# Will this change to a Trainium2 kernel pass its check?

The kernel runs 3 model parts in a row (sdxl, openelm, qwen317) on the 8 cores of one Trainium2 chip. It is written with Tile and Bass and kept as a source tree under src/, which a build step joins into one file. The check builds it, runs it in the instruction-level simulator with the race detector on, and compares the outputs with a reference. The source before the change passes.

## The change

~~~diff
--- a/src/common/consts.py
+++ b/src/common/consts.py
@@ -11,19 +11,22 @@
     return out.reshape(P, 4 * P)
 def copy(k, out, in_, engine=None):
     return lambda: (engine or k.nc.sync).dma_start(out=out, in_=in_)
-def early(k):
+def early(k, eps):
     nc = k.nc
-    k.ident, k.minus_half, k.zeros, k.ones = (k.tile(n) for n in ("ident", "minus_half", "zeros", "ones"))
+    k.ident, k.minus_half, k.zeros, k.ones, k.ones32, k.eps_row = (k.tile(n) for n in ("ident", "minus_half", "zeros", "ones", "ones32", "eps_row"))
     make_identity(nc, k.ident[:])
     nc.gpsimd.memset(k.minus_half[:], -0.5)
     nc.gpsimd.memset(k.zeros[:], 0.0)
     nc.gpsimd.memset(k.ones[0:1, :], 1.0)
+    nc.gpsimd.memset(k.ones32[0:1, :], 1.0)
+    nc.gpsimd.memset(k.eps_row[0:1, 0:1], 0.0)
+    nc.gpsimd.memset(k.eps_row[0:1, 1:2], eps)
     view = lambda t: t[0:64, 0:64].rearrange("p (h q r) -> p h q r", h=2, r=2)
     nc.gpsimd.tensor_copy(k.tile("regroup")[0:64, :].rearrange("p (h r q) -> p h q r", h=2, r=2), view(k.ident))
 def late(k):
     nc = k.nc
     sums, k.spread = k.tile("group_sums"), k.tile("spread")
-    table = nc.inline_tensor(np.stack([same_row(64), same_row(32)], axis=1).reshape(P, 2 * P), name="group_sums_table")
+    table = nc.inline_tensor(np.stack([same_row(64) / 2, same_row(32)], axis=1).reshape(P, 2 * P), name="group_sums_table")
     k.sums = {64: sums[:, 0, :], 32: sums[:, 1, :]}
     moves = nc.inline_tensor(spread(), name="spread_table")
     flat = lambda t: t[:].rearrange("p g q -> p (g q)")
--- a/src/common/norms.py
+++ b/src/common/norms.py
@@ -6,17 +6,20 @@
 def rstd_of(k, out, var, eps):
     k.nc.gpsimd.tensor_scalar_add(out, var, eps)
     k.nc.gpsimd.tensor_tensor(out=out, in0=out, in1=k.minus_half[:], op=ALU.pow)
-def layer_norm_pair(k, out, x, eps, tag, meanwhile=None):
+def layer_norm_pair(k, outs, xs, eps, tag, early=None, meanwhile=None):
     nc, s = k.nc, k.tile(f"{tag}_small")
-    raw, mv, avg, d, rstd = s[:, 0:12].rearrange("p (a b) -> p a b", b=6), s[:, 12:14], s[:, 14:16], s[:, 16:17], s[:, 17:18]
-    stats(nc, mv, [x[:, c, :] for c in range(2)], raw)
+    raw, mv, d, rstd = s[:, 0:12].rearrange("p (a b) -> p a b", b=6), s[:, 12:14], s[:, 16:17], s[:, 17:18]
+    stats(nc, mv, xs, raw)
     ps = k.bank("stat", [128, 2])
-    nc.tensor.matmul(ps[:], k.sums[64], mv, start=True, stop=True)
-    nc.vector.tensor_scalar(out=avg, in0=ps[:], scalar1=0.5, scalar2=None, op0=ALU.mult)
-    nc.vector.tensor_sub(d, mv[:, 0:1], avg[:, 0:1])
-    nc.vector.scalar_tensor_tensor(out=d, in0=d, scalar=d, in1=avg[:, 1:2], op0=ALU.mult, op1=ALU.add)
-    rstd_of(k, rstd, d, eps)
-    nc.vector.tensor_scalar(out=out, in0=x, scalar1=avg[:, 0:1], scalar2=rstd, op0=ALU.subtract, op1=ALU.mult)
+    nc.tensor.matmul(ps[:], k.ones32[0:1, :], k.eps_row[0:1, :], start=True, stop=False)
+    if early:
+        early()
+    nc.tensor.matmul(ps[:], k.sums[64], mv, start=False, stop=True)
+    nc.vector.tensor_sub(d, mv[:, 0:1], ps[:, 0:1])
+    nc.vector.scalar_tensor_tensor(out=d, in0=d, scalar=d, in1=ps[:, 1:2], op0=ALU.mult, op1=ALU.add)
+    nc.gpsimd.tensor_tensor(out=rstd, in0=d, in1=k.minus_half[:], op=ALU.pow)
+    for out, x in zip(outs, xs):
+        nc.vector.tensor_scalar(out=out, in0=x, scalar1=ps[:, 0:1], scalar2=rstd, op0=ALU.subtract, op1=ALU.mult)
     if meanwhile:
         meanwhile()
 def rms_split(k, out, x, eps, width, parts, tag, gain=None, meanwhile=None):
--- a/src/common/rows.py
+++ b/src/common/rows.py
@@ -1,18 +1,21 @@
 from src.common.core import BF16, P
 from src.common.vectors import bias_row
-def pair(ap):
-    return ap.rearrange("p (c n) -> p c n", c=2)
-def project(k, ps, steps, lhs, w, width, bias=None, more=False):
+def halves(ap):
+    n = ap.shape[-1] // 2
+    return [ap[:, 0:n], ap[:, n : 2 * n]]
+def project(k, outs, steps, lhs, w, width, bias=None, more=None, between=None):
     half, steps = width // 2, list(steps)
     if bias:
         row = bias_row(k, bias)
         steps.insert(0, (k.ones[0:1, 0:64], [row[:, j * width : (j + 1) * width] for j in range(2)]))
-    for i, n in enumerate(steps):
-        left, right = n if bias and i == 0 else (lhs(n), [w(n, j) for j in range(2)])
-        for c in range(2):
+    for c, ps in enumerate(outs):
+        if c and between:
+            between()
+        for i, n in enumerate(steps):
+            left, right = n if bias and i == 0 else (lhs(n), [w(n, j) for j in range(2)])
             for j in range(2):
-                out, rhs = ps[64 * j : 64 * j + 64, c, :], right[j][:, c * half : (c + 1) * half]
-                k.nc.tensor.matmul(out, left, rhs, start=i == 0 and not more == "rest", stop=i == len(steps) - 1 and more != "first")
+                rhs = right[j][:, c * half : (c + 1) * half]
+                k.nc.tensor.matmul(ps[64 * j : 64 * j + 64, :], left, rhs, start=i == 0 and more != "rest", stop=i == len(steps) - 1 and more != "first")
 def turned(k, columns):
     ps = k.bank("tr", [P, len(columns), P], BF16)
     for m, src in enumerate(columns):
--- a/src/schedule.py
+++ b/src/schedule.py
@@ -17,6 +17,7 @@
 from src.qwen317 import load as q_load
 from src.qwen317 import plan as q_plan
 from src.sdxl import ckv, crossattn, ffn, ln1, load, oproj, qkv, selfattn
+from src.sdxl import config as cfg
 from src.sdxl.plan import REGIONS
 LOADS = [
     "s_wk", "s_wv", "s_wq", "s_mem", "s_wckv", *[f"s_wo{g}" for g in range(4)],
@@ -35,7 +36,7 @@
     k.pid, k.pool_pid = k.nc.sync.partition_id(), k.nc.gpsimd.partition_id()
     load.x_tiles(k)
     load.columns(k)
-    consts.early(k)
+    consts.early(k, cfg.EPS)
     qkv.prepare(k)
     k.exchange.open(["s_kv_peer", "s_mix_all", "s_ckv_all"], held=2)
     o_load.halves(k)
@@ -50,7 +51,7 @@
     warm(k, 16)
     ln1.run(k)
     at(k, "s_qkv")
-    k.arena.set_banks(tr=(0, 1), mm=(2, 3, 4, 5), acc=(6, 7), stat=(7,), row=(2, 4), warm=(6,))
+    k.arena.set_banks(tr=(0, 1), mm=(2, 3, 4, 5), acc=(6, 7), stat=(7,), row=(2, 3, 4, 5), wide_row=(2, 4), tr3=(0, 1, 6), warm=(6,))
     qkv.run(k)
     resume(k, "s_attn")
     selfattn.attend(k)
@@ -59,7 +60,7 @@
     x1 = oproj.begin(k)
     o_load.rope(k)
     o_load.mask(k)
-    warm(k, 5)
+    warm(k, 11)
     at(k, "s_oproj")
     oproj.self_out(k, x1)
     k.exchange.open(["s_h3T_all1", "s_h3T_all0", "s_part_all1"], held=2)
--- a/src/sdxl/crossattn.py
+++ b/src/sdxl/crossattn.py
@@ -3,20 +3,19 @@
 from src.common.rows import project, tiles, transposed
 from src.sdxl import ckv
 from src.sdxl import config as cfg
-from src.sdxl.oproj import rows_bank
+from src.sdxl.oproj import ORDER, row_banks
 def queries(k):
-    nc, h2T, qc, ps = k.nc, k.tile("s_h2T"), k.tile("s_qc"), rows_bank(k)
+    nc, h2T, qc, outs = k.nc, k.tile("s_h2T"), k.tile("s_qc"), row_banks(k)
     ckv.flatten(k)
-    steps = [(j, m) for j in range(2) for m in range(5)]
-    project(k, ps, steps, lambda n: h2T[:, n[1], 64 * n[0] : 64 * n[0] + 64], lambda n, j: k.tile(f"s_wcq{n[0]}")[:, n[1], j * cfg.SPLIT : (j + 1) * cfg.SPLIT], cfg.SPLIT)
-    nc.scalar.activation(qc[:, 0:320], ps[:, 0, :], ACT.Copy, scale=cfg.SCALE)
-    nc.vector.tensor_scalar_mul(qc[:, 320:640], ps[:, 1, :], cfg.SCALE)
-    ckv.turn(k, 0)
+    weight = lambda n, j: k.tile(f"s_wcq{n[0]}")[:, n[1], j * cfg.SPLIT : (j + 1) * cfg.SPLIT]
+    project(k, outs, ORDER, lambda n: h2T[:, n[1], 64 * n[0] : 64 * n[0] + 64], weight, cfg.SPLIT, between=lambda: ckv.turn(k, 0))
+    nc.vector.tensor_scalar_mul(qc[:, 0:320], outs[0], cfg.SCALE)
+    nc.vector.tensor_scalar_mul(qc[:, 320:640], outs[1], cfg.SCALE)
+    ckv.turn(k, 1)
     transposed(k, k.tile("s_qcT"), tiles(qc, 5))
-    ckv.turn(k, 1)
 def scores(k, s):
     nc, qcT, kcT, pc, cmax = k.nc, k.tile("s_qcT"), k.tile("s_kcT"), k.tile("s_Pc"), k.tile("s_cmax")
-    view = k.bank("row", [P, 2, 512])[:].rearrange("p a (m q) -> p (a m) q", q=P)
+    view = k.bank("wide_row", [P, 2, 512])[:].rearrange("p a (m q) -> p (a m) q", q=P)
     for m in range(5):
         for j in range(2):
             rows, cols = slice(64 * s, 64 * s + 64), slice(64 * j, 64 * j + 64)
@@ -43,10 +42,11 @@
 def attend(k):
     scores(k, 0)
     scores(k, 1)
-    warm(k, 5)
+    warm(k, 7)
     turn(k, 0)
     turn(k, 1)
     mix(k, 0)
     mix(k, 1)
+    warm(k, 3)
     transposed(k, k.tile("s_mixcT"), tiles(k.tile("s_mixc"), 5))
 
--- a/src/sdxl/ffn.py
+++ b/src/sdxl/ffn.py
@@ -3,7 +3,7 @@
 from src.common.linear import chain
 from src.common.norms import layer_norm_pair
 from src.common.order import warm
-from src.common.rows import tiles, turned
+from src.common.rows import halves, tiles, turned
 from src.common.vectors import bias_row, column
 from src.sdxl import config as cfg
 def prepare(k):
@@ -12,7 +12,7 @@
         k.nc.gpsimd.tensor_copy(out, column(k, name).rearrange("p (j m) -> p m j", m=5))
 def norm_and_gather(k):
     x2, h3 = k.tile("s_x2"), k.tile("s_h3")
-    layer_norm_pair(k, h3[:], x2[:].rearrange("p (c n) -> p c n", c=2), cfg.EPS, "s_ln3", meanwhile=lambda: warm(k, 8))
+    layer_norm_pair(k, halves(h3), halves(x2), cfg.EPS, "s_ln3", lambda: warm(k, 3), lambda: warm(k, 6))
     turn = turned(k, tiles(h3, 5))[:].rearrange("p m (j h r q) -> p (m j) h r q", j=2, h=2, r=2)
     wide, tmp = k.tile("s_gb_m"), k.tile("s_ln3_t")
     view = lambda ap: ap.rearrange("p k (h q) -> p k h q", h=2)
--- a/src/sdxl/oproj.py
+++ b/src/sdxl/oproj.py
@@ -1,42 +1,41 @@
 from src.common.core import BF16, P
+from src.common.norms import layer_norm_pair
 from src.common.order import warm
-from src.common.rows import affine, by_tile, pair, project, tiles, turned
+from src.common.rows import affine, by_tile, halves, project, tiles, turned
 from src.common.vectors import column
-from src.common.norms import layer_norm_pair
 from src.sdxl import config as cfg
-def rows_bank(k):
-    return k.bank("row", [P, 2, 512])[:, :, 0:320]
+def row_banks(k):
+    return [k.bank("row", [P, 320])[:] for _ in range(2)]
 def begin(k):
-    ps, x = rows_bank(k), k.tile("s_xown")
+    outs, x = row_banks(k), k.tile("s_xown")
     own = lambda n, j: x[0:64, j * cfg.SPLIT : (j + 1) * cfg.SPLIT]
-    project(k, ps, [0], lambda n: k.tile("regroup")[0:64, :], own, cfg.SPLIT, bias="sdxl_b_o", more="first")
-    return ps
-def self_out(k, out):
+    project(k, outs, [0], lambda n: k.tile("regroup")[0:64, :], own, cfg.SPLIT, bias="sdxl_b_o", more="first")
+    return outs
+def self_out(k, outs):
     nc, got, mix, x1 = k.nc, k.tile("s_mix_all"), k.tile("s_mixO"), k.tile("s_x1")
-    ps = k.bank("tr", [P, 3, 256], BF16)
     for kt in range(3):
-        rows = 128 if kt < 2 else 64
+        rows, ps = 128 if kt < 2 else 64, k.bank("tr3", [P, 256], BF16)
         for r in range(8):
-            src = got[0:32, r, kt * P : kt * P + rows]
-            nc.tensor.transpose(ps[:rows, kt, 32 * r : 32 * r + 32], src, k.ident[0:32, 0:32])
-        k.copy("vav"[kt], mix[:rows, kt, :], ps[:rows, kt, :])
+            nc.tensor.transpose(ps[:rows, 32 * r : 32 * r + 32], got[0:32, r, kt * P : kt * P + rows], k.ident[0:32, 0:32])
+        k.copy("vav"[kt], mix[:rows, kt, :], ps[:rows, :])
     rows = lambda n: 128 if n[0] < 2 else 64
     lhs = lambda n: mix[: rows(n), n[0], 64 * n[1] : 64 * n[1] + 64]
     weight = lambda n, j: k.tile(f"s_wo{n[1]}")[: rows(n), n[0], j * cfg.SPLIT : (j + 1) * cfg.SPLIT]
-    project(k, out, [(kt, g) for g in range(4) for kt in range(3)], lhs, weight, cfg.SPLIT, more="rest")
+    project(k, outs, [(kt, g) for g in range(4) for kt in range(3)], lhs, weight, cfg.SPLIT, more="rest")
     h2, h2T = k.tile("s_h2"), k.tile("s_h2T")
-    layer_norm_pair(k, pair(h2[:]), out, cfg.EPS, "s_ln2", meanwhile=lambda: warm(k, 8))
-    nc.scalar.copy(pair(x1[:]), out)
+    layer_norm_pair(k, halves(h2), outs, cfg.EPS, "s_ln2", lambda: warm(k, 3), lambda: warm(k, 6))
+    for out, ps in zip(halves(x1), outs):
+        nc.scalar.copy(out, ps)
     view, tmp = (lambda t: t[:].rearrange("p m (j i) -> p m j i", j=2)), k.tile("s_ln2_t")
     gain, bias = (by_tile(column(k, f"sdxl_{n}_c"), 5, 64) for n in "gb")
-    for lo, hi in ((0, 3), (3, 5)):
+    for lo, hi in ((0, 2), (2, 5)):
         ps, part = turned(k, tiles(h2, 5)[lo:hi]), slice(lo, hi)
         affine(k, view(h2T)[:, part], view(ps), gain[:, part], bias[:, part], view(tmp)[:, part])
 def cross_out(k):
-    mT = k.tile("s_mixcT")
-    steps = [(j, m) for j in range(2) for m in range(5)]
-    out = rows_bank(k)
+    mT, outs = k.tile("s_mixcT"), row_banks(k)
     weight = lambda n, j: k.tile(f"s_wco{n[0]}")[:, n[1], j * cfg.SPLIT : (j + 1) * cfg.SPLIT]
-    project(k, out, steps, lambda n: mT[:, n[1], 64 * n[0] : 64 * n[0] + 64], weight, cfg.SPLIT, bias="sdxl_b_co")
-    k.nc.vector.tensor_add(pair(k.tile("s_x2")[:]), out, pair(k.tile("s_x1")[:]))
+    project(k, outs, ORDER, lambda n: mT[:, n[1], 64 * n[0] : 64 * n[0] + 64], weight, cfg.SPLIT, bias="sdxl_b_co")
+    for out, ps, x in zip(halves(k.tile("s_x2")), outs, halves(k.tile("s_x1"))):
+        k.nc.vector.tensor_add(out, ps, x)
+ORDER = [(j, m) for m in range(5) for j in range(2)]
 
--- a/src/sdxl/plan.py
+++ b/src/sdxl/plan.py
@@ -8,6 +8,8 @@
     region("zeros", [512], BF16, "start", "end"),
     region("minus_half", [1], F32, "start", "end"),
     region("ones", [128], BF16, "start", "q_in"),
+    region("ones32", [128], F32, "start", "s_ln3"),
+    region("eps_row", [2], F32, "start", "s_ln3"),
     region("regroup", [64], BF16, "start", "s_oproj"),
     region("vector_rows", [128], BF16, "start", "s_ckv"),
     region("vectors", [66], F32, "s_attn", "q_in"),
~~~

## Review

The diff replaces two-bank row tiles by single banks, adds the bank names wide_row and tr3, and renumbers row in set_banks in src/schedule.py. Which lines of src/ define set_banks and bank, and which lines request a bank under each name?

~~~text
$ grep -rnE 'set_banks|\.bank\(|def bank|rows_bank|row_banks|layer_norm_pair|project\(|pair\(' src
src/sdxl/selfattn.py:10:    nc, banks = k.nc, [k.bank("mm", [P, 512]) for _ in range(2)]
src/sdxl/selfattn.py:22:    p, pT, ps = k.tile(f"s_P{u % 4}"), k.tile(f"s_PT{u % 4}"), k.bank("tr", [P, 4, P], BF16)
src/sdxl/selfattn.py:42:    outs = [k.bank("acc", [P, 5, 65]) for _ in range(2)]
src/sdxl/ckv.py:7:        ps = k.bank("tr", [P, 4, P], BF16)
src/sdxl/ckv.py:12:def project(k):
src/sdxl/ckv.py:14:    ps = k.bank("mm", [P, 2, cfg.CK])
src/sdxl/ckv.py:28:    ps, lo = k.bank("tr", [P, 5, P], BF16), 5 * half
src/sdxl/crossattn.py:6:from src.sdxl.oproj import rows_bank
src/sdxl/crossattn.py:8:    nc, h2T, qc, ps = k.nc, k.tile("s_h2T"), k.tile("s_qc"), rows_bank(k)
src/sdxl/crossattn.py:11:    project(k, ps, steps, lambda n: h2T[:, n[1], 64 * n[0] : 64 * n[0] + 64], lambda n, j: k.tile(f"s_wcq{n[0]}")[:, n[1], j * cfg.SPLIT : (j + 1) * cfg.SPLIT], cfg.SPLIT)
src/sdxl/crossattn.py:19:    view = k.bank("row", [P, 2, 512])[:].rearrange("p a (m q) -> p (a m) q", q=P)
src/sdxl/crossattn.py:29:    nc, pc, pcT, tr = k.nc, k.tile("s_Pc"), k.tile("s_PcT"), k.bank("tr", [P, 5, P], BF16)
src/sdxl/crossattn.py:34:    nc, pcT, V, ps = k.nc, k.tile("s_PcT"), k.tile("s_Vc"), k.bank("acc", [P, 5, 65])
src/sdxl/ffn.py:4:from src.common.norms import layer_norm_pair
src/sdxl/ffn.py:15:    layer_norm_pair(k, h3[:], x2[:].rearrange("p (c n) -> p c n", c=2), cfg.EPS, "s_ln3", meanwhile=lambda: warm(k, 8))
src/sdxl/ffn.py:41:    ps, x2, row = k.bank(group, [P, cfg.QUARTER]), k.tile("s_x2"), bias_row(k, "sdxl_b_down")
src/sdxl/qkv.py:16:        ps = k.bank("mm", [P, 256])
src/sdxl/qkv.py:24:        ps = k.bank("mm", [P, cfg.GROUP_COLS])
src/sdxl/ln1.py:17:        ps = k.bank("tr", [P, 256], BF16)
src/sdxl/oproj.py:5:from src.common.norms import layer_norm_pair
src/sdxl/oproj.py:7:def rows_bank(k):
src/sdxl/oproj.py:8:    return k.bank("row", [P, 2, 512])[:, :, 0:320]
src/sdxl/oproj.py:10:    ps, x = rows_bank(k), k.tile("s_xown")
src/sdxl/oproj.py:12:    project(k, ps, [0], lambda n: k.tile("regroup")[0:64, :], own, cfg.SPLIT, bias="sdxl_b_o", more="first")
src/sdxl/oproj.py:16:    ps = k.bank("tr", [P, 3, 256], BF16)
src/sdxl/oproj.py:26:    project(k, out, [(kt, g) for g in range(4) for kt in range(3)], lhs, weight, cfg.SPLIT, more="rest")
src/sdxl/oproj.py:28:    layer_norm_pair(k, pair(h2[:]), out, cfg.EPS, "s_ln2", meanwhile=lambda: warm(k, 8))
src/sdxl/oproj.py:29:    nc.scalar.copy(pair(x1[:]), out)
src/sdxl/oproj.py:38:    out = rows_bank(k)
src/sdxl/oproj.py:40:    project(k, out, steps, lambda n: mT[:, n[1], 64 * n[0] : 64 * n[0] + 64], weight, cfg.SPLIT, bias="sdxl_b_co")
src/sdxl/oproj.py:41:    k.nc.vector.tensor_add(pair(k.tile("s_x2")[:]), out, pair(k.tile("s_x1")[:]))
src/qwen317/ffn.py:15:    ps = [k.bank("mm", [P, 512]) for _ in range(4)]
src/qwen317/ffn.py:23:    ps = k.bank("wide", [P, cfg.PIECE])
src/schedule.py:47:    k.arena.set_banks(tr=(0, 1, 6, 7), warm=(5,))
src/schedule.py:53:    k.arena.set_banks(tr=(0, 1), mm=(2, 3, 4, 5), acc=(6, 7), stat=(7,), row=(2, 4), warm=(6,))
src/schedule.py:58:    ckv.project(k)
src/schedule.py:76:    k.arena.set_banks(tr=(0, 1), mm=(4, 5, 2, 3), wide=(6,), stat=(7,), warm=(7,))
src/schedule.py:83:    k.arena.set_banks(tr=(0, 1), mm=(2, 3, 6), bg=(4, 5), wide=(6, 3), acc=(7,), stat=(7,), warm=(7,))
src/schedule.py:100:    o_attn.project(k)
src/schedule.py:122:    k.arena.set_banks(tr=(0, 1), mm=(2, 3, 6, 7), bg=(4, 5), wide=(0, 1), warm=(4,))
(66 lines in all)
~~~

The list shows requests under row, tr, acc, mm and wide, and set_banks calls at lines 47, 53, 76, 83 and 122 of src/schedule.py; the definitions were cut off. From those calls: in which order do begin, self_out, the cross-attention parts, ln3 and the warm calls run, and which rotation holds for each?

~~~text
$ cat -n src/schedule.py | sed -n '20,99p'
20	from src.sdxl.plan import REGIONS
21	LOADS = [
22	    "s_wk", "s_wv", "s_wq", "s_mem", "s_wckv", *[f"s_wo{g}" for g in range(4)],
23	    *[f"s_w{n}{j}" for n in ("cq", "co", "gate", "up") for j in range(2)], "s_wdown",
24	    "o_wq0", "o_wq1", "o_wkv", "o_wo0", "o_wo1", *[f"o_w{n}{c}" for n in ("gate", "up", "down") for c in range(2)],
25	    *[f"q_w{n}{j}" for n in ("gate", "up") for j in range(6)], "q_wdown0", "q_wdown1",
26	]
27	LAST = ["s_y_all0", "o_y_all0", "o_y_all1", "q_y_all"]
28	def at(k, stage):
29	    k.arena.now = AT[stage]
30	    k.stream.pump()
31	def resume(k, stage):
32	    k.stream.gate(k.exchange.sent)
33	    at(k, stage)
34	def sdxl(k):
35	    k.pid, k.pool_pid = k.nc.sync.partition_id(), k.nc.gpsimd.partition_id()
36	    load.x_tiles(k)
37	    load.columns(k)
38	    consts.early(k)
39	    qkv.prepare(k)
40	    k.exchange.open(["s_kv_peer", "s_mix_all", "s_ckv_all"], held=2)
41	    o_load.halves(k)
42	    small = vectors.load(k) + load.own_rows(k) + consts.late(k) + q_load.row_weights(k)
43	    k.later = o_load.rope_inputs(k) + o_load.mask_inputs(k) + o_load.gains(k)
44	    k.nc.gpsimd.tensor_copy(k.tile("s_cols32")[:], k.tile("s_cols")[:])
45	    k.stream.pump(until="s_wq")
46	    k.stream.small = small
47	    k.arena.set_banks(tr=(0, 1, 6, 7), warm=(5,))
48	    at(k, "s_ln1")
49	    k.stream.flush()
50	    warm(k, 16)
51	    ln1.run(k)
52	    at(k, "s_qkv")
53	    k.arena.set_banks(tr=(0, 1), mm=(2, 3, 4, 5), acc=(6, 7), stat=(7,), row=(2, 4), warm=(6,))
54	    qkv.run(k)
55	    resume(k, "s_attn")
56	    selfattn.attend(k)
57	    resume(k, "s_ckv")
58	    ckv.project(k)
59	    x1 = oproj.begin(k)
60	    o_load.rope(k)
61	    o_load.mask(k)
62	    warm(k, 5)
63	    at(k, "s_oproj")
64	    oproj.self_out(k, x1)
65	    k.exchange.open(["s_h3T_all1", "s_h3T_all0", "s_part_all1"], held=2)
66	    at(k, "s_cq")
67	    ffn.prepare(k)
68	    crossattn.queries(k)
69	    at(k, "s_cattn")
70	    crossattn.attend(k)
71	    at(k, "s_co")
72	    oproj.cross_out(k)
73	    at(k, "s_ln3")
74	    ffn.norm_and_gather(k)
75	    resume(k, "s_ffn1")
76	    k.arena.set_banks(tr=(0, 1), mm=(4, 5, 2, 3), wide=(6,), stat=(7,), warm=(7,))
77	    y1 = ffn.begin(k, 1, "wide")
78	    warm(k, 12)
79	    run(ffn.hidden(k, 1, "mm"))
80	    run(ffn.down(k, 1, "mm"))
81	    ffn.send_parts(k, 1)
82	    resume(k, "s_red1")
83	    k.arena.set_banks(tr=(0, 1), mm=(2, 3, 6), bg=(4, 5), wide=(6, 3), acc=(7,), stat=(7,), warm=(7,))
84	    k.filler.add(ffn.background(k, 0, "bg"))
85	    k.filler.take(4)
86	    ffn.reduce(k, 1, y1)
87	def openelm(k):
88	    k.exchange.open(["o_kvT_all", "o_h2T_all"], held=2)
89	    at(k, "o_in")
90	    k.nc.gpsimd.memset(k.tile("o_V")[:, :, :, 64:65], 1.0)
91	    o_inputs.run(k)
92	    at(k, "o_qkv")
93	    o_qkv.run(k)
94	    at(k, "o_kv")
95	    o_qkv.share_kv(k)
96	    resume(k, "o_attn")
97	    k.exchange.zero(["s_y_all1"])
98	    o_attn.attend(k)
99	    at(k, "o_wo")
~~~

The list shows bank requests through k.bank, and set_banks through k.arena, but its 40 lines omit the definitions. From those two names: in which files and lines are set_banks, bank and the warm helper defined?

~~~text
$ grep -rnE 'def (set_banks|bank|warm|at|resume|tile|copy|stats|turned|transposed|affine|by_tile|tiles|bias_row)\b|class ' src/common
src/common/arena.py:7:class Region:
src/common/arena.py:31:class Arena:
src/common/arena.py:38:    def tile(self, name):
src/common/arena.py:41:    def set_banks(self, **groups):
src/common/arena.py:43:    def bank(self, group, shape, dtype=mybir.dt.float32):
src/common/core.py:8:class Core:
src/common/core.py:12:    def tile(self, name):
src/common/core.py:17:    def bank(self, group, shape, dtype=F32):
src/common/core.py:19:    def copy(self, engine, out, in_):
src/common/stream.py:6:class Stream:
src/common/order.py:3:class Filler:
src/common/order.py:17:def warm(k, count, cols=512):
src/common/rows.py:16:def turned(k, columns):
src/common/rows.py:21:def tiles(rows, blocks):
src/common/rows.py:25:def transposed(k, out, columns):
src/common/rows.py:29:def affine(k, out, ps, gain, bias, tmp):
src/common/rows.py:32:def by_tile(column, blocks, *inner):
src/common/consts.py:12:def copy(k, out, in_, engine=None):
src/common/vectors.py:26:def bias_row(k, name):
src/common/exchange.py:5:class Exchange:
src/common/norms.py:2:def stats(nc, out, pieces, small):
~~~

Lines 53 to 75 of src/schedule.py put queries, attend, cross_out and norm_and_gather under the one rotation of line 53; the grep placed set_banks and bank at lines 41 and 43 of src/common/arena.py. How does bank pick a bank and a size, and how is an old tile in that bank released?

~~~text
$ cat -n src/common/arena.py | sed -n '1,70p'
1	from concourse import mybir
2	from src.common.stages import ORDER
3	SBUF_BYTES = 191 * 1024
4	BANKS = 8
5	BANK_BYTES = 2048
6	SIZES = {mybir.dt.float32: 4, mybir.dt.bfloat16: 2}
7	class Region:
8	    def __init__(self, name, shape, dtype, first, last, offset=None):
9	        self.name, self.shape, self.dtype, self.first, self.last, self.offset = name, shape, dtype, first, last, offset
10	        size = SIZES[dtype]
11	        for n in shape[1:]:
12	            size *= n
13	        self.bytes = -(-size // 32) * 32
14	    def meets(self, other):
15	        return self.first <= other.last and other.first <= self.last
16	def pack(regions, capacity=SBUF_BYTES):
17	    placed = [r for r in regions if r.offset is not None]
18	    for r in sorted(regions, key=lambda r: (r.first - r.last - 1) * r.bytes):
19	        if r.offset is not None:
20	            continue
21	        busy = sorted((o.offset, o.offset + o.bytes) for o in placed if o.meets(r))
22	        at = 0
23	        for lo, hi in busy:
24	            if at + r.bytes <= lo:
25	                break
26	            at = max(at, hi)
27	        assert at + r.bytes <= capacity, f"no room for {r.name} ({r.bytes} bytes, stages {r.first} to {r.last}) at {at}"
28	        r.offset = at
29	        placed.append(r)
30	    return {r.name: r for r in regions}
31	class Arena:
32	    def __init__(self, sbuf, psum, regions):
33	        self.sbuf, self.psum, self.regions, self.now, self.serial = sbuf, psum, pack(regions), 0, 0
34	        self.banks, self.turn = {}, {}
35	    def check(self, name):
36	        r = self.regions[name]
37	        assert r.first <= self.now <= r.last, f"{name} is planned for {ORDER[r.first]} to {ORDER[r.last]}, not {ORDER[self.now]}"
38	    def tile(self, name):
39	        r = self.regions[name]
40	        return self.sbuf.tile(list(r.shape), r.dtype, name=name, offset=r.offset)
41	    def set_banks(self, **groups):
42	        self.banks, self.turn = groups, dict.fromkeys(groups, 0)
43	    def bank(self, group, shape, dtype=mybir.dt.float32):
44	        choice = self.banks[group]
45	        first = choice[self.turn[group] % len(choice)]
46	        self.turn[group] += 1
47	        self.serial += 1
48	        return self.psum.tile(list(shape), dtype, name=f"{group}_{self.serial}", offset=first * BANK_BYTES)
~~~

The grep placed warm at line 17 of src/common/order.py. Since the diff adds warm calls between the two accumulating matmuls of layer_norm_pair, into which bank does warm write, and does each call take a fresh tile?

~~~text
$ cat -n src/common/order.py | sed -n '1,40p'
1	from concourse import mybir
2	from src.common.core import P
3	class Filler:
4	    def __init__(self):
5	        self.queue = []
6	    def add(self, work):
7	        self.queue.append(work)
8	    def take(self, units):
9	        while units > 0 and self.queue:
10	            try:
11	                next(self.queue[0])
12	                units -= 1
13	            except StopIteration:
14	                self.queue.pop(0)
15	    def drain(self):
16	        self.take(10**6)
17	def warm(k, count, cols=512):
18	    ps = k.bank("warm", [P, 512])
19	    for _ in range(count):
20	        k.nc.tensor.matmul(ps[:, 0:cols], k.ident[:], k.zeros[:, 0:cols], start=True, stop=True)
21	def after(tc, later, earlier, reason):
22	    info = mybir.DependencyInfo(mybir.DependencyClass.Sync, mybir.DependencyReason.DATA)
23	    tc.add_manual_dep(later, earlier.name, info, reason=reason)
~~~

The diff adds regions only in src/sdxl/plan.py, where ones32 and eps_row end at s_ln3. From that hunk: which regions stand near them, and what are their stages?

~~~text
$ cat -n src/sdxl/plan.py | sed -n '1,80p'
1	from src.common.arena import Region
2	from src.common.core import BF16, F32, P
3	from src.common.stages import AT
4	def region(name, shape, dtype, first, last):
5	    return Region(name, [P, *shape], dtype, AT[first], AT[last])
6	CONSTANTS = [
7	    region("ident", [128], BF16, "start", "end"),
8	    region("zeros", [512], BF16, "start", "end"),
9	    region("minus_half", [1], F32, "start", "end"),
10	    region("ones", [128], BF16, "start", "q_in"),
11	    region("regroup", [64], BF16, "start", "s_oproj"),
12	    region("vector_rows", [128], BF16, "start", "s_ckv"),
13	    region("vectors", [66], F32, "s_attn", "q_in"),
14	    region("bias_rows", [3, 1280], BF16, "start", "q_in"),
15	    region("group_sums", [2, 128], F32, "start", "end"),
16	    region("spread", [4, 128], F32, "start", "q_in"),
17	]
18	SMALL = [
19	    region("s_cols", [2, 10], BF16, "start", "s_qkv"),
20	    region("s_cols32", [2, 10], F32, "start", "s_qkv"),
21	    region("s_xown", [1280], BF16, "start", "s_oproj"),
22	]
23	WEIGHTS = [
24	    *[region(f"s_w{n}", [10, 320], BF16, "start", "s_qkv") for n in "qkv"],
25	    region("s_mem", [2048], BF16, "start", "s_ckv"),
26	    region("s_wckv", [2, 16, 160], BF16, "start", "s_ckv"),
27	    *[region(f"s_wo{g}", [3, 1280], BF16, "s_attn", "s_oproj") for g in range(4)],
28	    *[region(f"s_wcq{j}", [5, 1280], BF16, "s_ckv", "s_cq") for j in range(2)],
29	    *[region(f"s_wco{j}", [5, 1280], BF16, "s_oproj", "s_co") for j in range(2)],
30	    *[region(f"s_w{n}{j}", [5, 640], BF16, "s_oproj", "o_wo") for n in ("gate", "up") for j in range(2)],
31	    region("s_wdown", [5, 1280], BF16, "s_cq", "o_wo"),
32	]
33	WORK = [
34	    *[region(f"s_xt{t}", [1280], BF16, "start", "s_ln1") for t in range(2)],
35	    *[region(f"s_xn{t}", [1280], BF16, "s_ln1", "s_ln1") for t in range(2)],
36	    *[region(f"s_ln1_small{t}", [32], F32, "s_ln1", "s_ln1") for t in range(2)],
37	    region("s_hT", [10, 256], BF16, "s_ln1", "s_qkv"),
38	    region("s_QT", [3, 256], BF16, "s_qkv", "s_attn"),
39	    region("s_kv", [1418], BF16, "start", "s_attn"),
40	    region("s_kv_peer", [1418], BF16, "start", "s_attn"),
41	    *[region(f"s_P{n}", [512], BF16, "s_attn", "s_attn") for n in range(4)],
42	    *[region(f"s_PT{n}", [4, 128], BF16, "s_attn", "s_attn") for n in range(4)],
43	    region("s_nmax", [10], F32, "s_attn", "s_attn"),
44	    region("s_rec", [10], F32, "s_attn", "s_attn"),
45	    region("s_mix", [2, 320], BF16, "s_attn", "s_oproj"),
46	    region("s_mix_all", [8, 320], BF16, "start", "s_oproj"),
47	    region("s_mixO", [3, 256], BF16, "s_oproj", "s_oproj"),
48	    region("s_memT", [16, 128], BF16, "s_attn", "s_ckv"),
49	    region("s_ckv", [2, 160], BF16, "s_ckv", "s_cq"),
50	    region("s_ckv_all", [8, 2, 160], BF16, "start", "s_cattn"),
51	    *[region(f"s_c{n}", [1280], BF16, "s_cq", "s_cq") for n in "kv"],
52	    region("s_kcT", [10, 128], BF16, "s_cq", "s_cattn"),
53	    region("s_Vc", [20, 65], BF16, "s_cq", "s_cattn"),
54	    *[region(f"s_x{n}", [640], F32, a, b) for n, a, b in ((1, "s_oproj", "s_co"), (2, "s_co", "q_in"))],
55	    region("s_ln2_small", [32], F32, "s_oproj", "s_oproj"),
56	    region("s_h2", [640], BF16, "s_oproj", "s_oproj"),
57	    region("s_h2T", [5, 128], BF16, "s_oproj", "s_cq"),
58	    region("s_qc", [640], BF16, "s_cq", "s_cq"),
59	    region("s_qcT", [5, 128], BF16, "s_cq", "s_cattn"),
60	    region("s_cmax", [10], F32, "s_cattn", "s_cattn"),
61	    region("s_crec", [10], F32, "s_cattn", "s_cattn"),
62	    region("s_Pc", [10, 128], BF16, "s_cattn", "s_cattn"),
63	    region("s_PcT", [10, 128], BF16, "s_cattn", "s_cattn"),
64	    region("s_mixc", [640], BF16, "s_cattn", "s_cattn"),
65	    region("s_mixcT", [5, 128], BF16, "s_cattn", "s_co"),
66	    region("s_ln2_t", [5, 128], F32, "s_oproj", "s_oproj"),
67	    region("s_ln3_t", [10, 32], F32, "s_ln3", "s_ln3"),
68	    region("s_gb_m", [2, 10], F32, "s_cq", "s_ln3"),
69	    region("s_ln3_small", [32], F32, "s_ln3", "s_ln3"),
70	    region("s_h3", [640], BF16, "s_ln3", "s_ln3"),
71	    *[region(f"s_h3T{par}", [10, 32], BF16, "s_ln3", "s_red1") for par in range(2)],
72	    region("s_h3T_all1", [8, 320], BF16, "s_oproj", "s_ffn1"),
73	    region("s_h3T_all0", [8, 320], BF16, "s_oproj", "o_wo"),
74	    *[region(f"s_act{n}", [256], BF16, "s_ffn1", "o_wo") for n in range(2)],
75	    region("s_hid1", [5, 256], BF16, "s_ffn1", "s_ffn1"),
76	    region("s_hid0", [5, 256], BF16, "s_red1", "o_wo"),
77	    region("s_part1", [4, 2, 320], BF16, "s_ffn1", "o_qkv"),
78	    region("s_part_all1", [8, 320], BF16, "s_oproj", "s_red1"),
79	    region("s_part0", [4, 2, 320], BF16, "s_red1", "o_red0"),
80	    region("s_part_all0", [8, 320], BF16, "o_ffn0", "q_in"),
~~~

bank places a tile at its group's next bank, warm takes one tile in bank 6 under line 53 and stat lies in 7, so bank sharing needs the overlap rule. The diff also halves k.sums[64], drops pair and rows_bank, adds ORDER and uses tile.shape: which lines of src/ still use those names?

~~~text
$ grep -rnE '\bORDER\b|rows_bank|\bsums\b|import.*\b(pair|rows_bank)\b|\bpair\(|layer_norm_pair|group_sums|\.shape\b|consts\.early|tile_pool|def same_row|rstd_of\(' src
src/sdxl/crossattn.py:6:from src.sdxl.oproj import rows_bank
src/sdxl/crossattn.py:8:    nc, h2T, qc, ps = k.nc, k.tile("s_h2T"), k.tile("s_qc"), rows_bank(k)
src/sdxl/plan.py:15:    region("group_sums", [2, 128], F32, "start", "end"),
src/sdxl/ffn.py:4:from src.common.norms import layer_norm_pair
src/sdxl/ffn.py:15:    layer_norm_pair(k, h3[:], x2[:].rearrange("p (c n) -> p c n", c=2), cfg.EPS, "s_ln3", meanwhile=lambda: warm(k, 8))
src/sdxl/ln1.py:11:        rstd_of(k, rstd, mv[:, 1:2], cfg.EPS)
src/sdxl/oproj.py:3:from src.common.rows import affine, by_tile, pair, project, tiles, turned
src/sdxl/oproj.py:5:from src.common.norms import layer_norm_pair
src/sdxl/oproj.py:7:def rows_bank(k):
src/sdxl/oproj.py:10:    ps, x = rows_bank(k), k.tile("s_xown")
src/sdxl/oproj.py:28:    layer_norm_pair(k, pair(h2[:]), out, cfg.EPS, "s_ln2", meanwhile=lambda: warm(k, 8))
src/sdxl/oproj.py:29:    nc.scalar.copy(pair(x1[:]), out)
src/sdxl/oproj.py:38:    out = rows_bank(k)
src/sdxl/oproj.py:41:    k.nc.vector.tensor_add(pair(k.tile("s_x2")[:]), out, pair(k.tile("s_x1")[:]))
src/schedule.py:38:    consts.early(k)
src/common/stages.py:1:ORDER = [
src/common/stages.py:5:AT = {name: n for n, name in enumerate(ORDER)}
src/common/arena.py:2:from src.common.stages import ORDER
src/common/arena.py:9:        self.name, self.shape, self.dtype, self.first, self.last, self.offset = name, shape, dtype, first, last, offset
src/common/arena.py:37:        assert r.first <= self.now <= r.last, f"{name} is planned for {ORDER[r.first]} to {ORDER[r.last]}, not {ORDER[self.now]}"
src/common/arena.py:40:        return self.sbuf.tile(list(r.shape), r.dtype, name=name, offset=r.offset)
src/common/stream.py:3:    if len(src.shape) < 3 or src.ap[1][0] == src.shape[-1]:
src/common/stream.py:5:    return [(out[:, m], src[:, m]) for m in range(src.shape[1])]
src/common/rows.py:3:def pair(ap):
src/common/rows.py:35:        view = view.unsqueeze(len(view.shape))
src/common/rows.py:36:    return view.to_broadcast([P, blocks, view.shape[2], *inner]) if inner else view
src/common/consts.py:4:def same_row(period):
src/common/consts.py:25:    sums, k.spread = k.tile("group_sums"), k.tile("spread")
src/common/consts.py:26:    table = nc.inline_tensor(np.stack([same_row(64), same_row(32)], axis=1).reshape(P, 2 * P), name="group_sums_table")
src/common/consts.py:27:    k.sums = {64: sums[:, 0, :], 32: sums[:, 1, :]}
src/common/consts.py:30:    return [copy(k, flat(sums), table[:, :]), copy(k, flat(k.spread), moves[:, :])]
src/common/norms.py:6:def rstd_of(k, out, var, eps):
src/common/norms.py:9:def layer_norm_pair(k, out, x, eps, tag, meanwhile=None):
src/common/norms.py:14:    nc.tensor.matmul(ps[:], k.sums[64], mv, start=True, stop=True)
src/common/norms.py:18:    rstd_of(k, rstd, d, eps)
src/common/norms.py:25:    for n, (sums, cols) in enumerate(parts):
src/common/norms.py:27:    for n, (sums, cols) in enumerate(parts):
src/common/norms.py:28:        nc.tensor.matmul(ps[:], sums, s[:, n : n + 1], start=n == 0, stop=n == len(parts) - 1)
src/openelm/inputs.py:21:    rms_split(k, h[:], ps[:], cfg.EPS, cfg.WIDTH, [(k.sums[32], slice(0, cfg.PIECE))], "o_rms1", k.tile("o_row_g_a")[:], meanwhile=lambda: k.filler.take(2))
src/openelm/attn.py:50:    rms_split(k, h2[:], out[:], cfg.EPS, cfg.WIDTH, [(k.sums[32], slice(0, cfg.PIECE))], "o_rms2", k.tile("o_row_g_m")[:], meanwhile=lambda: k.filler.take(2))
(41 lines in all)
~~~

The diff imports cfg into src/schedule.py, and the earlier lines of that file call set_banks again at 122. From that file: where are the PSUM pool and the Core built, and where is the packed plan assembled?

~~~text
$ cat -n src/schedule.py | sed -n '98,150p'
98	    o_attn.attend(k)
99	    at(k, "o_wo")
100	    o_attn.project(k)
101	    k.filler.drain()
102	    warm(k, 10)
103	    resume(k, "o_ffn0")
104	    k.exchange.open(["o_part_all0", "o_part_all1", "q_hT_all", "s_part_all0", "s_y_all1"], held=2)
105	    ffn.send_parts(k, 0)
106	    ffn.send_out(k, 1)
107	    k.exchange.zero(LAST)
108	    run(o_ffn.work(k, 0, "mm"))
109	    k.stream.gate(k.exchange.sent)
110	    k.filler.add(o_ffn.work(k, 1, "bg"))
111	    k.filler.take(6)
112	    at(k, "o_red0")
113	    o_ffn.total(k, 0, "wide")
114	    at(k, "q_in")
115	    q_inputs.run(k)
116	    q_inputs.residual(k)
117	    ffn.reduce(k, 0, ffn.begin(k, 0, "wide"))
118	    k.filler.drain()
119	    k.exchange.open(["q_part_all", *LAST], held=0)
120	def qwen(k):
121	    resume(k, "q_ffn")
122	    k.arena.set_banks(tr=(0, 1), mm=(2, 3, 6, 7), bg=(4, 5), wide=(0, 1), warm=(4,))
123	    q_ffn.run(k, lambda: (ffn.send_out(k, 0), k.exchange.to_first("o_y_all0", k.tile("o_y0")[:])))
124	    o_ffn.total(k, 1, "bg")
125	    warm(k, 18)
126	    k.exchange.to_first("o_y_all1", k.tile("o_y1")[:])
127	    for par in (1, 0):
128	        ffn.store(k, par)
129	    o_ffn.store(k, 0)
130	    at(k, "q_out")
131	    q_ffn.finish(k)
132	    q_ffn.store(k)
133	    o_ffn.store(k, 1)
134	def run_all(tc, ins, outs):
135	    k = Core(tc, ins, outs)
136	    with tc.sbuf_pool(name="arena", bufs=1) as sbuf, tc.psum_pool(name="banks", bufs=1) as psum, tc.manual_schedule():
137	        k.arena = Arena(sbuf, psum, REGIONS + o_plan.REGIONS + q_plan.REGIONS)
138	        loads = {**load.weights(k), **o_load.weights(k), **q_load.weights(k)}
139	        k.stream = Stream(k, [(name, loads[name]) for name in LOADS])
140	        k.exchange, k.filler = Exchange(k), Filler()
141	        sdxl(k)
142	        openelm(k)
143	        qwen(k)
144	        k.exchange.close()
~~~

The old pair and rows_bank names occur in files the diff rewrites, but one of 41 lines was not shown, so a reader of k.sums[64] outside layer_norm_pair is open; run_all uses manual_schedule with bufs=1. Which lines under src/qwen317 use sums, and which rows and weights regions do they plan?

~~~text
$ grep -rnE 'sums|region\(|rms_split|\bpair\b' src/qwen317
src/qwen317/inputs.py:2:from src.common.norms import rms_split
src/qwen317/inputs.py:18:    rms_split(k, h[:], y[:], cfg.EPS, cfg.WIDTH, parts, "q_rms", meanwhile=lambda: k.filler.take(3))
src/qwen317/plan.py:5:    region("q_weigh", [2, 128], F32, "start", "q_in"),
src/qwen317/plan.py:6:    *[region(f"q_w{n}{j}", [3 if j < 5 else 1, 768], BF16, START[n][j], "q_ffn") for n in ("gate", "up") for j in range(6)],
src/qwen317/plan.py:7:    *[region(f"q_wdown{c}", [6, 1024], BF16, ("q_in", "q_ffn")[c], "q_ffn") for c in range(2)],
src/qwen317/plan.py:8:    region("q_rms_small", [8], F32, "q_in", "q_in"),
src/qwen317/plan.py:9:    region("q_rms_sq", [384], BF16, "q_in", "q_in"),
src/qwen317/plan.py:10:    region("q_h", [384], BF16, "q_in", "q_in"),
src/qwen317/plan.py:11:    region("q_hT", [16, 16], BF16, "q_in", "q_ffn"),
src/qwen317/plan.py:12:    region("q_hT_all", [8, 256], BF16, "o_ffn0", "q_ffn"),
src/qwen317/plan.py:13:    region("q_x", [256], BF16, "q_in", "q_out"),
src/qwen317/plan.py:14:    *[region(f"q_act{n}", [128], BF16, "q_ffn", "q_ffn") for n in range(2)],
src/qwen317/plan.py:15:    region("q_hid", [6, 128], BF16, "q_ffn", "q_ffn"),
src/qwen317/plan.py:16:    region("q_part", [4, 512], BF16, "q_ffn", "end"),
src/qwen317/plan.py:17:    region("q_part_all", [8, 256], BF16, "q_in", "q_out"),
src/qwen317/plan.py:18:    region("q_y", [256], BF16, "q_out", "end"),
src/qwen317/plan.py:19:    region("q_y_all", [8, 256], BF16, "o_ffn0", "end"),
~~~

src/qwen317 names no sums, so halving k.sums[64] meets no reader there. Two of the remaining points are library rules: tiles at one pool's overlapping offsets under manual_schedule, and scalar1 taken from PSUM as ps[:, 0:1]. Which lines of lib/concourse state the overlap waits, a scalar-operand space check, or shape on a tile?

~~~text
$ grep -rnE 'overlap(s|ping)?\b.*(tile|offset|dep|wait|release)|(tile|offset|dep).*overlap|scalar[12]?\b.*(PSUM|psum|Psum)|(PSUM|psum).*scalar|def manual_schedule|def shape\(self' lib/concourse
(library or docs, not printed)
~~~

Line 1193 of lib/concourse/bass.py concerns the scalar operands of custom operations, which leaves scalar1 of tensor_scalar open. The diff adds regions of 512 and 32 bytes: which other regions in src/ live from start to s_ln3, and in what stage order, to judge pack's 191*1024 bytes?

~~~text
$ grep -rnE '"[oq]_.*(BF16|F32)|START|^ORDER|"start", "s_ln1"|"s_oproj", "s_cq"' src
src/sdxl/plan.py:34:    *[region(f"s_xt{t}", [1280], BF16, "start", "s_ln1") for t in range(2)],
src/sdxl/plan.py:57:    region("s_h2T", [5, 128], BF16, "s_oproj", "s_cq"),
src/qwen317/plan.py:3:START = {"gate": ["o_attn"] * 6, "up": ["o_ffn0"] * 4 + ["q_in"] * 2}
src/qwen317/plan.py:5:    region("q_weigh", [2, 128], F32, "start", "q_in"),
src/qwen317/plan.py:6:    *[region(f"q_w{n}{j}", [3 if j < 5 else 1, 768], BF16, START[n][j], "q_ffn") for n in ("gate", "up") for j in range(6)],
src/qwen317/plan.py:7:    *[region(f"q_wdown{c}", [6, 1024], BF16, ("q_in", "q_ffn")[c], "q_ffn") for c in range(2)],
src/qwen317/plan.py:8:    region("q_rms_small", [8], F32, "q_in", "q_in"),
src/qwen317/plan.py:9:    region("q_rms_sq", [384], BF16, "q_in", "q_in"),
src/qwen317/plan.py:10:    region("q_h", [384], BF16, "q_in", "q_in"),
src/qwen317/plan.py:11:    region("q_hT", [16, 16], BF16, "q_in", "q_ffn"),
src/qwen317/plan.py:12:    region("q_hT_all", [8, 256], BF16, "o_ffn0", "q_ffn"),
src/qwen317/plan.py:13:    region("q_x", [256], BF16, "q_in", "q_out"),
src/qwen317/plan.py:14:    *[region(f"q_act{n}", [128], BF16, "q_ffn", "q_ffn") for n in range(2)],
src/qwen317/plan.py:15:    region("q_hid", [6, 128], BF16, "q_ffn", "q_ffn"),
src/qwen317/plan.py:16:    region("q_part", [4, 512], BF16, "q_ffn", "end"),
src/qwen317/plan.py:17:    region("q_part_all", [8, 256], BF16, "q_in", "q_out"),
src/qwen317/plan.py:18:    region("q_y", [256], BF16, "q_out", "end"),
src/qwen317/plan.py:19:    region("q_y_all", [8, 256], BF16, "o_ffn0", "end"),
src/common/stages.py:1:ORDER = [
src/common/stages.py:2:    "start", "s_ln1", "s_qkv", "s_attn", "s_ckv", "s_oproj", "s_cq", "s_cattn", "s_co", "s_ln3", "s_ffn1",
src/openelm/plan.py:4:    region("o_cs_in", [64], BF16, "start", "s_oproj"),
src/openelm/plan.py:5:    region("o_cs32", [64], F32, "s_ckv", "s_oproj"),
src/openelm/plan.py:6:    region("o_g_in", [2, 64], BF16, "start", "s_oproj"),
src/openelm/plan.py:7:    region("o_rope", [2, 4, 64], F32, "s_ckv", "o_qkv"),
src/openelm/plan.py:8:    region("o_qtok", [1], F32, "start", "s_oproj"),
src/openelm/plan.py:9:    region("o_ktok", [256], F32, "start", "s_oproj"),
src/openelm/plan.py:10:    region("o_mask", [256], BF16, "s_ckv", "o_attn"),
src/openelm/plan.py:11:    region("o_row_g_a", [384], BF16, "start", "o_in"),
src/openelm/plan.py:12:    region("o_row_g_m", [384], BF16, "start", "o_wo"),
src/openelm/plan.py:13:    region("o_halves", [2, 128], BF16, "start", "q_ffn"),
src/openelm/plan.py:16:    *[region(f"o_wq{n}", [2, 3, 768], BF16, "s_ffn1", "o_qkv") for n in range(2)],
src/openelm/plan.py:17:    region("o_wkv", [2, 4, 3, 192], BF16, "s_ffn1", "o_qkv"),
src/openelm/plan.py:18:    *[region(f"o_wo{c}", [6, 768], BF16, "s_ffn1", "o_wo") for c in range(2)],
src/openelm/plan.py:19:    *[region(f"o_w{n}{c}", [2, 3, 448], BF16, "o_in", "q_ffn") for n in ("gate", "up") for c in range(2)],
src/openelm/plan.py:20:    *[region(f"o_wdown{c}", [4, 768], BF16, "o_in", "q_ffn") for c in range(2)],
src/openelm/plan.py:23:    *[region(f"o_rms{n}_small", [8], F32, s, s) for n, s in ((1, "o_in"), (2, "o_wo"))],
src/openelm/plan.py:24:    *[region(f"o_rms{n}_sq", [384], BF16, s, s) for n, s in ((1, "o_in"), (2, "o_wo"))],
src/openelm/plan.py:25:    region("o_h1", [384], BF16, "o_in", "o_in"),
src/openelm/plan.py:26:    region("o_h1T", [3, 128], BF16, "o_in", "o_qkv"),
src/openelm/plan.py:27:    region("o_sq", [4, 64], F32, "o_qkv", "o_qkv"),
(66 lines in all)
~~~

Regions printed for s_oproj sum to about 167,000 of 195,584 bytes, so 544 more bytes likely fit. Still open are tr3, warm and stat tiles at overlapping PSUM offsets, and scalar1 read from PSUM. What do the docs, the remaining written rules, state on overlapping offsets, manual scheduling, accumulation and scalar operands in PSUM?

~~~text
$ grep -rnE 'manual_schedule|offset=|overlapping (tile|byte|range|memory|address)|[Ss]calar.*PSUM|PSUM.*scalar|start=(True|False)' docs
(library or docs, not printed)
~~~

docs/trainium-docs/programming-models/02-tile.md line 48 says a tile at an overlapping offset still gets its waits before its first write, and line 184 that inside a manual_schedule region without engines= every engine keeps its written order. The lines showed no rule on scalar1 in PSUM. Open points remain, among them that operand and the unread ckv bodies and build.py. Does the changed kernel pass?

## Verdict

1. The change splits row pairs into single banks, spreads transposes over tr3, folds eps and the factor 0.5 into the stat matmul, and keeps mean and variance in PSUM.
2. Banks: src/common/arena.py 43-48 rotates each group. row gives begin 2,3; queries 4,5; cross_out 2,3. wide_row gives scores 2-3, then 4-5. tr3 takes 0, 1, 6; stat 7; warm 6. Early warm writes bank 6 (order.py 17-20), not the open sum in 7. The diff reads tr3's bank 6 in k.copy before early warm is written.
3. Overlapping offsets keep their waits (02-tile.md 48), and run_all (schedule.py 136) holds the written order per engine (02-tile.md 184), so no later tile overtakes a reader.
4. Values: the printed readers of sums elsewhere use k.sums[32], and src/qwen317 has none. One of 41 lines was not shown, so this stays slightly open.
5. Memory: ones32 and eps_row add 544 bytes; the s_oproj regions total about 167,000 of 195,584. Fragmentation was not worked through; likely harmless.
6. Open: scalar1 in PSUM, the engine order inside ckv.turn, and the second name ORDER under build.py. The scalar operand weighs most; it is likely accepted, since bass.py 1193 admits PSUM for custom operations. Passing is likely.

Forecast: passes.

## The check

~~~text
tile_stack_sdxl_openelm_qwen317.py: 36 modules, 1370 lines
Relative error of output 0 in the simulator: 4.971e-03
Relative error of output 1 in the simulator: 6.188e-03
Relative error of output 2 in the simulator: 7.301e-03
1 passed
~~~

## What the pass rests on

The run passed with relative errors of 4.971e-03, 6.188e-03 and 7.301e-03, which answers that the changed kernel passes. The early warm tile in bank 6, against the open stat sum in bank 7, stands out from the earlier lines. What does 02-tile.md, whose line 48 was cut, say happens when an older overlapping tile is still used afterwards?

~~~text
$ cat -n docs/trainium-docs/programming-models/02-tile.md | sed -n '44,68p'
(library or docs, not printed)
~~~

The passed kernel is now in src/, so the lines of the diff can be checked in place. Which lines of src/ now hold set_banks with warm, the early warm calls and the two stat matmuls?

~~~text
$ grep -rnE 'set_banks\(|lambda: warm|stat", \[|early|eps_row|sums\[64\]' src
src/sdxl/plan.py:12:    region("eps_row", [2], F32, "start", "s_ln3"),
src/sdxl/ffn.py:15:    layer_norm_pair(k, halves(h3), halves(x2), cfg.EPS, "s_ln3", lambda: warm(k, 3), lambda: warm(k, 6))
src/sdxl/oproj.py:26:    layer_norm_pair(k, halves(h2), outs, cfg.EPS, "s_ln2", lambda: warm(k, 3), lambda: warm(k, 6))
src/schedule.py:39:    consts.early(k, cfg.EPS)
src/schedule.py:48:    k.arena.set_banks(tr=(0, 1, 6, 7), warm=(5,))
src/schedule.py:54:    k.arena.set_banks(tr=(0, 1), mm=(2, 3, 4, 5), acc=(6, 7), stat=(7,), row=(2, 3, 4, 5), wide_row=(2, 4), tr3=(0, 1, 6), warm=(6,))
src/schedule.py:77:    k.arena.set_banks(tr=(0, 1), mm=(4, 5, 2, 3), wide=(6,), stat=(7,), warm=(7,))
src/schedule.py:84:    k.arena.set_banks(tr=(0, 1), mm=(2, 3, 6), bg=(4, 5), wide=(6, 3), acc=(7,), stat=(7,), warm=(7,))
src/schedule.py:123:    k.arena.set_banks(tr=(0, 1), mm=(2, 3, 6, 7), bg=(4, 5), wide=(0, 1), warm=(4,))
src/common/arena.py:41:    def set_banks(self, **groups):
src/common/consts.py:14:def early(k, eps):
src/common/consts.py:16:    k.ident, k.minus_half, k.zeros, k.ones, k.ones32, k.eps_row = (k.tile(n) for n in ("ident", "minus_half", "zeros", "ones", "ones32", "eps_row"))
src/common/consts.py:22:    nc.gpsimd.memset(k.eps_row[0:1, 0:1], 0.0)
src/common/consts.py:23:    nc.gpsimd.memset(k.eps_row[0:1, 1:2], eps)
src/common/norms.py:9:def layer_norm_pair(k, outs, xs, eps, tag, early=None, meanwhile=None):
src/common/norms.py:13:    ps = k.bank("stat", [128, 2])
src/common/norms.py:14:    nc.tensor.matmul(ps[:], k.ones32[0:1, :], k.eps_row[0:1, :], start=True, stop=False)
src/common/norms.py:15:    if early:
src/common/norms.py:16:        early()
src/common/norms.py:17:    nc.tensor.matmul(ps[:], k.sums[64], mv, start=False, stop=True)
src/common/norms.py:27:    ps, rstd = k.bank("stat", [128, 1]), s[:, 4:5]
src/openelm/load.py:32:    ps = k.bank("stat", [P, 64])
~~~

Line 48 of 02-tile.md makes a tile's first write wait for the last use of older tiles on its bytes; lines 13 to 17 of src/common/norms.py run early between two matmuls into one stat tile. Does the build still succeed when line 54 of src/schedule.py puts warm into bank 7, where stat lies?

Line 54 of src/schedule.py keeps warm in bank 6 and stat in bank 7, so the early warm matmuls at line 16 of src/common/norms.py never touch the bank of the sum opened at line 14 and closed at line 17. With warm in bank 7, the first warm write must wait for the last use of the stat tile, which comes after the matmul of line 17. Under manual_schedule that matmul stands behind the warm write on the tensor engine, so neither can issue.

~~~diff
--- a/src/schedule.py
+++ b/src/schedule.py
@@ -51,7 +51,7 @@
     warm(k, 16)
     ln1.run(k)
     at(k, "s_qkv")
-    k.arena.set_banks(tr=(0, 1), mm=(2, 3, 4, 5), acc=(6, 7), stat=(7,), row=(2, 3, 4, 5), wide_row=(2, 4), tr3=(0, 1, 6), warm=(6,))
+    k.arena.set_banks(tr=(0, 1), mm=(2, 3, 4, 5), acc=(6, 7), stat=(7,), row=(2, 3, 4, 5), wide_row=(2, 4), tr3=(0, 1, 6), warm=(7,))
     qkv.run(k)
     resume(k, "s_attn")
     selfattn.attend(k)
~~~

The build likely stops with a deadlock from Tile's scheduler: the warm tile at the early call waits for the release of the stat tile in bank 7, whose later matmul is written behind it.

~~~text
tile_stack_sdxl_openelm_qwen317.py: 36 modules, 1370 lines
E   concourse.bass_interp.DeadlockException: Deadlock detected!
E   Tile warm_61_978 (needed by I-979, InstMatmult from src/common/order.py:20) is waiting for a slot of tag 'offset=14336 bytes=2048 bufs=1 align_bytes=32' of pool 'banks' (bufs=1); all of that tag's slots are held by stat_60_976.
E   If the tiles on a line above must be live at the same time, raise bufs= for their tag or give some of them another tag.
E   If tiles on the same bytes must be live at the same time, give one of them other bytes, for example with offset= or a larger ring window.
Core 0 deadlocked waiting for tile slot warm_61_978 (space=PSUM, bytes=262144, tag=Some("offset=14336 bytes=2048 bufs=1 align_bytes=32_banks_98")) in I-979
(cores stuck: [0]; every core's waits and its program are in check.log)
1 failed
~~~

## Why

In src/schedule.py, line 54 gives stat bank 7 and warm bank 6. In src/common/norms.py, layer_norm_pair opens its sum in the stat tile at line 14, makes the early warm call at line 16 and closes the sum at line 17. This version passed. With only warm moved to bank 7, Tile's scheduler stopped the build: warm_61_978 waited for a slot held by stat_60_976. The closing matmul is written behind that warm call, inside tc.manual_schedule(). That run bears out the bank choice; the runs do not isolate tr3, the row banks, the eps fold or the scalar operand in PSUM. Before the change and in the version that passed, layer_norm_pair has no warm write to the stat bank between that tile's first write and last use; the try that put one there failed.

Read before the verdict: src/schedule.py:20-99, src/common/arena.py:1-70, src/common/order.py:1-40, src/sdxl/plan.py:1-80, src/schedule.py:98-150.
